# Will this change to a Trainium2 kernel pass its check?

The kernel runs 3 model parts in a row (bertl, mixerl, mpt1b) on the 8 cores of one Trainium2 chip. It is written with Tile and Bass and kept as a source tree under src/, which a build step joins into one file. The check builds it, runs it in the instruction-level simulator with the race detector on, and compares the outputs with a reference. The source before the change passes.

## The change

~~~diff
--- a/src/bertl/attention.py
+++ b/src/bertl/attention.py
@@ -11,23 +11,24 @@
     s.dve.wait(k.free[7])
 def project(k):
     flips = lambda tiles, dve: chain(*(inproj.flip_tile(k, j, dve) for j in tiles))
-    run(flips(range(3), True))
+    run(flips(range(4), True))
     columns(k)
     run(inproj.queries_keys(k, 0, 0, dve=True))
-    run(flips((3, 4), True))
+    run(flips((4, 5), True))
     run(inproj.queries_keys(k, 0, 320, dve=True))
     other = scores.both(k, 0, ((0, 4), (4, 1)))
-    weave(flips((5, 6, 7), False), other)
+    weave(flips((6, 7, 8), False), other)
     weave(inproj.queries_keys(k, 1, 0), other)
-    weave(flips((8, 9), False), other)
+    weave(flips((9,), False), other)
+    first = inproj.values(k, 0)
+    run(first, 1)
+    scores.rows(k)
+    weave(inproj.queries_keys(k, 1, 320), other)
     run(other)
+    run(first, 1)
     scores.rows(k)
-    last = inproj.queries_keys(k, 1, 320)
-    run(last, 3)
-    scores.rows(k)
-    run(last)
     other = scores.both(k, 1, ((0, 1), (1, 4)))
-    weave(inproj.values(k, 0), other)
+    weave(first, other, 2)
     scores.rows(k)
     weave(inproj.values(k, 1), other, 2)
     run(other)
--- a/src/bertl/loads.py
+++ b/src/bertl/loads.py
@@ -8,13 +8,12 @@
     k.stream.load(k.a[vecs], loads, queue)
 def head(k):
     a, ins, load, act = k.a, k.ins, k.stream.load, k.nc.scalar
+    vectors(k, "vecs0", VECS, act)
     for j in range(2 * BLOCK):
         load(a[f"x{j}"], [(a[f"x{j}"][:], ins["bertl_x"][j * 128 : (j + 1) * 128, :])], act if j == 1 else None)
         if j in (1, 2, 4):
             n = {1: "q", 2: "k", 4: "v"}[j]
             load(a["w" + n], [(a["w" + n][:], ins["bertl_w_" + n][:, :].rearrange("(p k) m -> p k m", k=8))], act)
-        if j == 3:
-            vectors(k, "vecs0", VECS, act)
     load(a["bv"], [(a["bv"][:], ins["bertl_b_v"][:].unsqueeze(0).broadcast_to([128, 128]))], act)
 def own_rows(k):
     a = k.a
--- a/src/bertl/plan.py
+++ b/src/bertl/plan.py
@@ -5,9 +5,9 @@
     "wo": (34816, (128, 8, 1024), BF, 0, 1),
     "hi": (34816, (96, 1024), BF, 2, 3),
     "lo": (36864, (96, 1024), BF, 2, 3),
-    "hidB": (38912, (128, 4, 4, 128), BF, 3, 4),
+    "hidB": (38912, (128, 4, 4, 128), BF, 3, 3),
     "wu": (51200, (128, 8, 512), BF, 0, 3),
-    "wd": (59392, (128, 4, 1024), BF, 0, 4),
+    "wd": (59392, (128, 4, 1024), BF, 0, 3),
     "recvA": (86016, (128, 8, 96), BF, 0, 1),
     "recvB": (87552, (128, 8, 64), BF, 0, 1),
     "y0B": (86016, (64, 1024), BF, 4, 5),
--- a/src/mixerl/plan.py
+++ b/src/mixerl/plan.py
@@ -13,8 +13,8 @@
     "h": (187904, (96, 1024), BF, 3, 3),
     "h1": (189952, (128, 4, 128), BF, 3, 3),
     "o2": (190976, (128, 6, 128), BF, 3, 3),
-    "n1": (196096, (96, 1024), BF, 3, 4),
-    "n1T": (203264, (128, 2, 8, 48), BF, 3, 4),
+    "n1": (196096, (96, 1024), BF, 3, 3),
+    "n1T": (206848, (128, 2, 8, 48), BF, 3, 4),
     "alln0": (88576, (128, 8, 8, 48), BF, 3, 4),
     "alln1": (94720, (128, 8, 8, 48), BF, 3, 4),
     "mhid0": (109056, (128, 4, 3, 128), BF, 4, 4),
--- a/src/mpt1b/plan.py
+++ b/src/mpt1b/plan.py
@@ -7,12 +7,13 @@
     "pn": (117248, (96, 1024), BF, 5, 5),
     "pnT": (119296, (128, 8, 32), BF, 5, 5),
 }
-for _i in range(4):
-    PLAN[f"pwd{_i}"] = (34816 + 8192 * _i, (128, 8, 512), BF, 5, 5)
+for _i, _at in enumerate((187904, 196096, 51200, 59392)):
+    PLAN[f"pwd{_i}"] = (_at, (128, 8, 512), BF, 4, 5)
 for _i in range(2):
     PLAN[f"pwu{_i}"] = (150016 + 16384 * _i, (128, 16, 512), BF, 2, 5)
 for _i in range(8):
     PLAN[f"prp{_i}"] = (100864 + 1024 * _i, (128, 512), BF, 5, 5)
     PLAN[f"ppart{_i}"] = (109056 + 1024 * _i, (128, 512), BF, 5, 5)
-    PLAN[f"y2_{_i}"] = (67584 + 1024 * _i, (16, 512), BF, 5, 5)
+for _i in range(2):
+    PLAN[f"y2_{_i}"] = (67584 + 4096 * _i, (16, 2048), BF, 5, 5)
 
--- a/src/mpt1b/rows.py
+++ b/src/mpt1b/rows.py
@@ -47,7 +47,7 @@
         full = s.pe.mark(nc.tensor.matmul(bank, lhsT=a["s16"][:], rhs=a[f"prp{i}"][:], start=False, stop=True))
         line = s.dve if i % 2 else s.act
         line.wait(full)
-        e = line.mark((nc.vector.tensor_copy if i % 2 else nc.scalar.copy)(out=a[f"y2_{i}"][:], in_=bank))
+        e = line.mark((nc.vector.tensor_copy if i % 2 else nc.scalar.copy)(out=a[f"y2_{g}"][:, 512 * n : 512 * n + 512], in_=bank))
         s.ends(full, a["ident"], a["y1"], a["s16"], a[f"prp{i}"])
-        s.ends(e, a[f"y2_{i}"], a.pairs[2 + i % 4 // 2])
+        s.ends(e, a[f"y2_{g}"], a.pairs[2 + i % 4 // 2])
 
--- a/src/schedule.py
+++ b/src/schedule.py
@@ -21,8 +21,7 @@
     k = Ctx(tc, ins, outs)
     k.a = Arena(tc.nc, plan_of([plan.PLAN, bertl_plan.PLAN, mixerl_plan.PLAN, mpt1b_plan.PLAN]))
     k.sems, k.stream = Sems(tc), stream.Stream(k)
-    k.every = [tc.nc.dram_tensor(f"every{i}", list(o.shape), BF) for i, o in enumerate(outs[:2])]
-    k.pieces = [tc.nc.dram_tensor(f"piece{i}", [128, 512], BF) for i in range(len(PIECES))]
+    k.every = [tc.nc.dram_tensor(f"every{i}", list(o.shape), BF) for i, o in enumerate(outs)]
     with tc.manual_schedule():
         tc.nc.scalar.preload_act_table_set("natural_log_exp_and_others")
         bertl_loads.head(k)
@@ -74,23 +73,21 @@
         rows.norm_b(k)
         for m in range(4):
             up(k, "wu", "allxA0", "hidA0", m, "bertl")
-            if m == 2:
-                k.stream.use(stream.HEAD)
-                k.stream.gate()
-                mpt1b_loads.up(k)
         rows.flip_b(k)
         link.gather(a["allxB"][:], a["x1TB"][:], "R p k t -> S p R k t")
         rows.keep(k, "A")
-        for j in range(3):
-            mlp.down(k, a["wd"], a["hidA0"], j, a[f"part{j}"])
+        up(k, "wu", "allxA1", "hidA1", 0, "bertl")
+        k.stream.use(stream.HEAD)
+        k.stream.gate()
+        mpt1b_loads.up(k)
+        for j in range(6):
+            mlp.down(k, a["wd"], a[f"hidA{j // 3}"], j % 3, a[f"part{j}"])
             send_part(k, link, f"rp{j}", f"part{j}")
-        for m in range(4):
-            up(k, "wu", "allxA1", "hidA1", m, "bertl")
-        for j in range(3, 6):
-            mlp.down(k, a["wd"], a["hidA1"], j - 3, a[f"part{j}"])
-            send_part(k, link, f"rp{j}", f"part{j}")
-        rows.keep(k, "B")
-        up(k, "wu", "allxB", "hidB", 0, "bertl")
+            if j < 3:
+                up(k, "wu", "allxA1", "hidA1", j + 1, "bertl")
+            if j == 4:
+                rows.keep(k, "B")
+                up(k, "wu", "allxB", "hidB", 0, "bertl")
         rows.add_up(k, "A", [0, 1, 2, 3, 4], residual=True)
         up(k, "wu", "allxB", "hidB", 1, "bertl")
         rows.add_up(k, "A", [5])
@@ -99,14 +96,16 @@
         link.scatter(a["ht"][:], a["h"][:], "R (j q) (S c) -> S (R q) j c", S=8, q=16)
         for m in range(2, 4):
             up(k, "wu", "allxB", "hidB", m, "bertl")
+        warm(k, 4, 0)
         for j in (6, 7):
             mlp.down(k, a["wd"], a["hidB"], j - 6, a[f"part{j}"])
-        warm(k, 18, 0)
+        warm(k, 14, 0)
         tokens.up(k)
         tokens.down(k)
         link.scatter(a["ot"][:], a["o2"][:], "R (S q) j c -> S (j q) (R c)", S=8, q=16)
         mlp.down(k, a["wd"], a["hidB"], 2, a["part8"])
-        warm(k, 18, 0)
+        mlp.down(k, a["wd"], a["hidB"], 3, a["part9"])
+        warm(k, 12, 0)
         channels.norm(k)
 def third_link(k):
     a = k.a
@@ -116,44 +115,44 @@
         for c in range(2):
             link.gather(a[f"alln{c}"][:], a["n1T"][:, c], "R p k t -> S p R k t", hold=True)
         channels.keep(k)
-        mlp.down(k, a["wd"], a["hidB"], 3, a["part9"])
-        warm(k, 10, 0)
+        warm(k, 16, 0)
         for j in range(6, 10):
             send_part(k, link, f"rp{j}", f"part{j}")
         rows_out(k, link, 0, 0, 6, a["y0A"][:])
         folds = iter(range(16))
-        for c in range(2):
-            for m in range(4):
-                up(k, "cwu", f"alln{c}", f"mhid{c}", m, "mixerl")
+        for m in range(4):
+            up(k, "cwu", "alln0", "mhid0", m, "mixerl")
+            mpt1b_rows.fold(k, next(folds))
+            if m == 1:
+                k.stream.gate()
+                mpt1b_loads.down(k)
+        up(k, "cwu", "alln1", "mhid1", 0, "mixerl")
+        for j in range(6):
+            mlp.down(k, a["cwd"], a[f"mhid{j // 3}"], j % 3, a[f"mpart{j}"])
+            send_part(k, link, f"mrp{j}", f"mpart{j}")
+            for _ in range(2):
                 mpt1b_rows.fold(k, next(folds))
-                if (c, m) == (0, 3):
-                    k.stream.gate()
-                    mpt1b_loads.down(k)
-            for j in range(3 * c, 3 * c + 3):
-                mlp.down(k, a["cwd"], a[f"mhid{c}"], j % 3, a[f"mpart{j}"])
-                send_part(k, link, f"mrp{j}", f"mpart{j}")
-                if j < 4:
-                    for _ in range(2):
-                        mpt1b_rows.fold(k, next(folds))
-                if j == 3:
-                    rows.add_up(k, "B", [6, 7, 8, 9])
-                if j == 4:
-                    channels.begin(k, 0, [0, 1, 2])
+            if j < 3:
+                up(k, "cwu", "alln1", "mhid1", j + 1, "mixerl")
+            if j == 3:
+                rows.add_up(k, "B", [6, 7, 8, 9])
+            if j == 4:
+                channels.begin(k, 0, [0, 1, 2])
         channels.finish(k, 0, [3], lambda made: mpt1b_rows.norm(k, made))
         rows.second_norm(k, "B")
 def fourth_link(k):
     a = k.a
-    every = [k.every[0][768:1280, :], k.every[1][:, :], *(p[:, :] for p in k.pieces)]
+    every = [k.every[0][768:1280, :], k.every[1][:, :], k.every[2][:, :]]
     with Link(k, "mpt", 19, [a[n][:] for n in ("palln", *(f"prp{i}" for i in range(8)))] + every) as link:
         mpt1b_rows.flip(k)
         link.gather(a["palln"][:], a["pnT"][:], "R p k t -> S p R k t", hold=True)
-        channels.finish(k, 1, [4, 5])
-        warm(k, 10, 0)
-        rows_out(k, link, 0, 6, 10, a["y0B"][:])
-        rows_out(k, link, 1, 0, 6, a["y1"][:])
+        warm(k, 16, 0)
         for m in range(8):
             mlp.up(k, a[f"pwu{m // 4}"], a["palln"], a["phid"], m, None, 0, wm=m % 4)
             if m == 1:
+                channels.finish(k, 1, [4, 5])
+                rows_out(k, link, 0, 6, 10, a["y0B"][:])
+                rows_out(k, link, 1, 0, 6, a["y1"][:])
                 k.stream.gate()
                 copy_out(k, 0, range(10))
                 copy_out(k, 1, range(6))
@@ -164,14 +163,18 @@
                 finish_piece(k, link, i - LAG)
         for i in range(len(PIECES) - LAG, len(PIECES)):
             finish_piece(k, link, i)
+def y2_rows(k, g, cols):
+    return (t[128 * g : 128 * g + 128, cols].rearrange("(j r q) c -> j r q c", r=8, q=8) for t in (k.every[2], k.outs[2]))
 def finish_piece(k, link, i):
     g, n = PIECES[i]
     mpt1b_rows.finish(k, i)
-    out = k.outs[2][128 * g : 128 * g + 128, 512 * n : 512 * n + 512]
-    dst, out = (t.rearrange("(j r q) c -> j r q c", r=8, q=8) for t in (k.pieces[i][:, :], out))
-    home.send(k, link, lambda r: dst[:, r], k.a[f"y2_{i}"][:])
-    with k.tc.If(k.pid == 0):
-        for j in range(2):
-            k.nc.sync.dma_start(out=out[j, 0], in_=k.a[f"y2_{i}"][8 * j : 8 * j + 8, :])
-            k.nc.sync.dma_start(out=out[j, 1:], in_=dst[j, 1:])
+    dst, _ = y2_rows(k, g, slice(512 * n, 512 * n + 512))
+    home.send(k, link, lambda r: dst[:, r], k.a[f"y2_{g}"][:, 512 * n : 512 * n + 512])
+    if n >= 2:
+        cols = slice(0, 1536) if n == 2 else slice(1536, 2048)
+        src, out = y2_rows(k, g, cols)
+        with k.tc.If(k.pid == 0):
+            for j in range(2):
+                k.nc.sync.dma_start(out=out[j, 0], in_=k.a[f"y2_{g}"][8 * j : 8 * j + 8, cols])
+                k.nc.sync.dma_start(out=out[j, 1:], in_=src[j, 1:])
 
~~~

## Review

The change itself moves memory offsets, link phases, load order and output copies. Which files make up src/?

~~~text
$ wc -l src/*
    1 src/NAME
   47 src/bertl/attention.py
    6 src/bertl/config.py
   70 src/bertl/inproj.py
   33 src/bertl/loads.py
   60 src/bertl/plan.py
   61 src/bertl/probs.py
  122 src/bertl/rows.py
   43 src/bertl/scores.py
  206 src/build.py
   37 src/common/arena.py
   39 src/common/consts.py
   16 src/common/ctx.py
   23 src/common/exchange.py
   27 src/common/flip.py
   15 src/common/home.py
   11 src/common/layout.py
   35 src/common/mlp.py
   27 src/common/norms.py
   10 src/common/order.py
   14 src/common/plan.py
   47 src/common/section.py
   42 src/common/stream.py
    9 src/common/warm.py
    6 src/main.py
   58 src/mixerl/channels.py
    6 src/mixerl/config.py
    7 src/mixerl/loads.py
   26 src/mixerl/plan.py
   41 src/mixerl/tokens.py
    3 src/mpt1b/config.py
    6 src/mpt1b/loads.py
   17 src/mpt1b/plan.py
   52 src/mpt1b/rows.py
  176 src/schedule.py
 1399 total
~~~

The listing shows src/common/arena.py at 37 lines, which likely places the tiles by the offsets of the plans. How does the arena allot memory, and what do the two last plan fields do?

~~~text
$ cat -n src/common/arena.py | sed -n '1,37p'
1	from src.common.ctx import BF, F32
2	BASE = 16512
3	SIZE = 212800
4	BYTES = {BF: 2, F32: 4}
5	def plan_of(layers):
6	    plan = {}
7	    for rows in layers:
8	        for name, row in rows.items():
9	            assert name not in plan, name
10	            plan[name] = row
11	    return plan
12	def check(plan):
13	    spans = []
14	    for name, (off, shape, dt, first, last) in plan.items():
15	        size = BYTES[dt]
16	        for n in shape[1:]:
17	            size *= n
18	        assert off % 32 == 0 and off + size <= SIZE, (name, off, size)
19	        spans.append((off, off + size, first, last, name))
20	    spans.sort()
21	    for i, (lo, hi, first, last, name) in enumerate(spans):
22	        for lo2, hi2, first2, last2, name2 in spans[i + 1 :]:
23	            if lo2 >= hi:
24	                break
25	            assert last < first2 or last2 < first, f"{name} [{lo}, {hi}) and {name2} [{lo2}, {hi2}) share bytes in one phase"
26	class Arena:
27	    def __init__(self, nc, plan):
28	        check(plan)
29	        self.nc, self.plan, self.placed = nc, plan, {}
30	        self.pairs = [nc.alloc_psum_tensor(f"pair{i}", [128, 2, 512], F32) for i in range(4)]
31	    def __getitem__(self, name):
32	        if name not in self.placed:
33	            off, shape, dt, _, _ = self.plan[name]
34	            self.placed[name] = self.nc.alloc_sbuf_tensor_at(name, list(shape), dt, offset=BASE + off)
35	        return self.placed[name]
36	    def bank(self, i):
37	        return self.pairs[i // 2][:, i % 2, :]
~~~

The listing shows src/bertl/plan.py at 60 lines, the largest of the plans the change edits. Which tiles lie at which offsets and in which phases for the first layer?

~~~text
$ cat -n src/bertl/plan.py | sed -n '1,60p'
1	from src.common.ctx import BF, F32
2	PLAN = {
3	    "part": (4384, (128, 10, 2, 2), F32, 0, 1),
4	    "bv": (4544, (128, 128), BF, 0, 0),
5	    "wo": (34816, (128, 8, 1024), BF, 0, 1),
6	    "hi": (34816, (96, 1024), BF, 2, 3),
7	    "lo": (36864, (96, 1024), BF, 2, 3),
8	    "hidB": (38912, (128, 4, 4, 128), BF, 3, 4),
9	    "wu": (51200, (128, 8, 512), BF, 0, 3),
10	    "wd": (59392, (128, 4, 1024), BF, 0, 4),
11	    "recvA": (86016, (128, 8, 96), BF, 0, 1),
12	    "recvB": (87552, (128, 8, 64), BF, 0, 1),
13	    "y0B": (86016, (64, 1024), BF, 4, 5),
14	    "allxA0": (88576, (128, 8, 8, 48), BF, 0, 2),
15	    "allxA1": (94720, (128, 8, 8, 48), BF, 0, 2),
16	    "allxB": (100864, (128, 8, 8, 64), BF, 1, 3),
17	    "xT0": (129536, (128, 8, 640), BF, 0, 0),
18	    "xT1": (139776, (128, 8, 640), BF, 0, 0),
19	    "s": (133632, (128, 1024), F32, 1, 2),
20	    "t": (137728, (128, 1024), F32, 1, 3),
21	    "s2": (141824, (128, 1024), F32, 1, 4),
22	    "x1TA": (145920, (128, 2, 8, 48), BF, 1, 1),
23	    "t2": (145920, (128, 1024), F32, 2, 4),
24	    "wq": (150016, (128, 8, 128), BF, 0, 0),
25	    "wk": (152064, (128, 8, 128), BF, 0, 0),
26	    "wv": (154112, (128, 8, 128), BF, 0, 0),
27	    "q0": (156160, (128, 1280), BF, 0, 1),
28	    "q1": (158720, (128, 1280), BF, 0, 1),
29	    "k0": (161280, (128, 1280), BF, 0, 1),
30	    "k1": (163840, (128, 1280), BF, 0, 1),
31	    "v": (168960, (128, 10, 256), BF, 0, 1),
32	    "nm": (174080, (128, 10, 128), BF, 0, 1),
33	    "mixA": (176640, (128, 8, 96), BF, 0, 1),
34	    "mixB": (178176, (128, 8, 64), BF, 0, 1),
35	    "xbA": (183808, (96, 1024), F32, 0, 1),
36	    "xbB": (187904, (64, 1024), F32, 0, 1),
37	    "xoA": (192000, (96, 1024), BF, 0, 0),
38	    "xoB": (194048, (64, 1024), BF, 0, 0),
39	    "nrmB": (192000, (64, 1024), BF, 1, 2),
40	    "nrmA": (196096, (96, 1024), BF, 1, 1),
41	    "r_bab": (198144, (96, 1024), F32, 0, 2),
42	    "x1TB": (202240, (128, 8, 64), BF, 2, 2),
43	    "hidA0": (203264, (128, 4, 3, 128), BF, 2, 2),
44	    "hidA1": (206336, (128, 4, 3, 128), BF, 2, 2),
45	    "y0A": (209408, (96, 1024), BF, 2, 4),
46	}
47	for _i, _n in enumerate(("bo", "ga", "ba", "gm", "bm", "bd")):
48	    PLAN["r_" + _n] = (67584 + 2048 * _i, (96, 1024), BF, 0, 4 if _n in ("gm", "bm") else 2)
49	for _i in range(4):
50	    PLAN[f"p{_i}"] = (109056 + 2048 * _i, (128, 2, 512), BF, 1, 1)
51	PLAN["ls"] = (117248, (128, 512), F32, 1, 1)
52	PLAN["rec"] = (119296, (128, 512), F32, 1, 1)
53	for _j in range(10):
54	    PLAN[f"x{_j}"] = (109056 + 2048 * _j, (128, 1024), BF, 0, 0)
55	for _j in range(6):
56	    PLAN[f"part{_j}"] = (109056 + 2048 * _j, (128, 1024), BF, 2, 3)
57	    PLAN[f"rp{_j}"] = (121344 + 2048 * _j, (128, 1024), BF, 1, 3)
58	for _j in range(4):
59	    PLAN[f"part{6 + _j}"] = (43008 + 2048 * _j, (128, 1024), BF, 3, 4)
60	    PLAN[f"rp{6 + _j}"] = (100864 + 2048 * _j, (128, 1024), BF, 4, 4)
~~~

The arena check refuses two tiles that share bytes when their phase spans overlap, on declared phases alone; the plan gives pwd tiles bytes of wu, wd, n1 and h. How are sections, semaphores and waits counted?

~~~text
$ cat -n src/common/section.py | sed -n '1,47p'
1	class Line:
2	    def __init__(self, section, eng, sem):
3	        self.section, self.eng, self.sem, self.n, self.seen = section, eng, sem, 0, {}
4	    def mark(self, inst):
5	        inst.then_inc(self.sem, 1)
6	        self.n += 1
7	        return self, self.n
8	    def wait(self, *marks):
9	        for m in marks:
10	            if isinstance(m, list):
11	                self.wait(*m)
12	            elif m is not None and m[0].section is self.section and self.seen.get(m[0], 0) < m[1]:
13	                self.eng.wait_ge(m[0].sem, m[1])
14	                self.seen[m[0]] = m[1]
15	    def last(self):
16	        return (self, self.n) if self.n else None
17	class Sems:
18	    def __init__(self, tc):
19	        names = ("pe", "act", "dve", "pool")
20	        self.sets = [{n: tc.alloc_semaphore(f"{n}_{i}") for n in names} for i in range(3)]
21	        self.turn = 0
22	    def take(self):
23	        self.turn += 1
24	        return self.sets[self.turn % len(self.sets)]
25	class Section:
26	    def __init__(self, k, name):
27	        self.k, self.name = k, name
28	    def __enter__(self):
29	        nc, sems = self.k.nc, self.k.sems.take()
30	        self.pe = Line(self, nc.tensor, sems["pe"])
31	        self.act = Line(self, nc.scalar, sems["act"])
32	        self.dve = Line(self, nc.vector, sems["dve"])
33	        self.pool = Line(self, nc.gpsimd, sems["pool"])
34	        self.done = {}
35	        self.k.s = self
36	        self.guard = self.k.tc.tile_critical(name=self.name, done=self.done)
37	        self.guard.__enter__()
38	        return self
39	    def ends(self, mark, *tensors):
40	        if mark[0].section is self:
41	            self.done.setdefault((mark[0].sem, mark[1]), []).extend(t[:] for t in tensors)
42	    def __exit__(self, *exc):
43	        if exc[0] is None:
44	            for line in (self.pe, self.act, self.dve, self.pool):
45	                if line.n:
46	                    self.done.setdefault((line.sem, line.n), [])
47	        return self.guard.__exit__(*exc)
~~~

The pwd loads rely on Tile to order them against wu, wd, n1 and h. Where do the docs speak of done lists and overlap?

~~~text
$ grep -rnE 'tile_critical|manual_schedule|overlap|acquire|shared_outs|block_collective' docs
(library or docs, not printed)
~~~

The diff showed h, h1, o2, n1 and alln, but not every row of the mixerl plan. What is the whole list of rows in the mixerl plan?

~~~text
$ grep -rnE . src/mixerl/plan.py
1:from src.common.ctx import BF, F32
2:PLAN = {
3:    "wtu": (6144, (128, 6, 512), BF, 0, 4),
4:    "wtd": (12288, (128, 4, 768), BF, 0, 4),
5:    "cwu": (18432, (128, 8, 512), BF, 0, 4),
6:    "cwd": (26624, (128, 4, 1024), BF, 0, 4),
7:    "r_gt": (79872, (96, 1024), BF, 0, 4),
8:    "r_bt": (81920, (96, 1024), BF, 0, 4),
9:    "r_bcd": (83968, (96, 1024), BF, 0, 4),
10:    "ht": (4544, (128, 6, 128), BF, 1, 3),
11:    "ot": (194048, (96, 1024), BF, 1, 3),
12:    "x1m": (183808, (96, 1024), F32, 3, 4),
13:    "h": (187904, (96, 1024), BF, 3, 3),
14:    "h1": (189952, (128, 4, 128), BF, 3, 3),
15:    "o2": (190976, (128, 6, 128), BF, 3, 3),
16:    "n1": (196096, (96, 1024), BF, 3, 4),
17:    "n1T": (203264, (128, 2, 8, 48), BF, 3, 4),
18:    "alln0": (88576, (128, 8, 8, 48), BF, 3, 4),
19:    "alln1": (94720, (128, 8, 8, 48), BF, 3, 4),
20:    "mhid0": (109056, (128, 4, 3, 128), BF, 4, 4),
21:    "mhid1": (112128, (128, 4, 3, 128), BF, 4, 4),
22:    "y1": (204800, (96, 1024), BF, 4, 5),
23:}
24:for _j, _at in enumerate((67584, 69632, 71680, 77824, 133632, 135680)):
25:    PLAN[f"mpart{_j}"] = (115200 + 2048 * _j, (128, 1024), BF, 4, 4)
26:    PLAN[f"mrp{_j}"] = (_at, (128, 1024), BF, 3, 4)
~~~

The plans showed y1 at 204800 to 206848, n1T's new place right above it, and ot at 194048 inside the new pwd0. How does attention weave its generators and waits?

~~~text
$ cat -n src/bertl/attention.py | sed -n '1,47p'
1	from itertools import chain
2	from src.bertl import inproj, probs, scores
3	from src.common.order import run, weave
4	from src.common.section import Section
5	def columns(k):
6	    nc, a, s = k.nc, k.a, k.s
7	    out = a.bank(7)[:, :22]
8	    s.dve.wait(s.pe.mark(nc.tensor.matmul(out, lhsT=a["vecs0"][:], rhs=a["ident"][:22, :22], start=True, stop=True)))
9	    k.free[7] = s.dve.mark(nc.vector.tensor_copy(out=a["cols0"][:], in_=out))
10	    s.act.wait(k.free[7])
11	    s.dve.wait(k.free[7])
12	def project(k):
13	    flips = lambda tiles, dve: chain(*(inproj.flip_tile(k, j, dve) for j in tiles))
14	    run(flips(range(3), True))
15	    columns(k)
16	    run(inproj.queries_keys(k, 0, 0, dve=True))
17	    run(flips((3, 4), True))
18	    run(inproj.queries_keys(k, 0, 320, dve=True))
19	    other = scores.both(k, 0, ((0, 4), (4, 1)))
20	    weave(flips((5, 6, 7), False), other)
21	    weave(inproj.queries_keys(k, 1, 0), other)
22	    weave(flips((8, 9), False), other)
23	    run(other)
24	    scores.rows(k)
25	    last = inproj.queries_keys(k, 1, 320)
26	    run(last, 3)
27	    scores.rows(k)
28	    run(last)
29	    other = scores.both(k, 1, ((0, 1), (1, 4)))
30	    weave(inproj.values(k, 0), other)
31	    scores.rows(k)
32	    weave(inproj.values(k, 1), other, 2)
33	    run(other)
34	def attention(k):
35	    a = k.a
36	    with Section(k, "attention") as s:
37	        project(k)
38	        steps = probs.pipeline(k)
39	        while next(steps) < 2:
40	            pass
41	        s.ends(s.dve.last(), a["mixA"])
42	        run(steps)
43	        names = [f"x{j}" for j in range(10)] + [f"p{i}" for i in range(4)]
44	        names += ["xT0", "xT1", "ident", "wq", "wk", "wv", "vecs0", "cols0", "q0", "q1", "k0", "k1", "v", "bv", "nm", "part", "ls", "rec"]
45	        for line in (s.pe, s.act, s.dve):
46	            s.ends(line.last(), *(a[n] for n in names), *a.pairs)
47	        s.ends(s.dve.last(), a["mixB"])
~~~

The change moves flips, queries_keys and values against one another, and the lines so far did not show their banks. Which banks, waits and marks does each generator step in inproj use?

~~~text
$ cat -n src/bertl/inproj.py | sed -n '1,70p'
1	from src.bertl.config import COL
2	from src.common.ctx import ACT, ALU
3	def flip_tile(k, j, dve=True):
4	    nc, a, s = k.nc, k.a, k.s
5	    x, out = a[f"x{j}"], a[f"xT{j // 5}"]
6	    c = slice(j % 5 * 128, (j % 5 + 1) * 128)
7	    k.xt_ready[j] = []
8	    for half in range(2):
9	        i = 2 * (j % 2) + half
10	        bank = a.bank(i)
11	        s.pe.wait(k.free[i])
12	        for n in range(4):
13	            f = 4 * half + n
14	            mm = nc.tensor.matmul(bank[:, n * 128 : (n + 1) * 128], lhsT=x[:, f::8], rhs=a["ident"][:], start=True, stop=True)
15	        full = s.pe.mark(mm)
16	        src, dst = bank.rearrange("p (n t) -> p n t", n=4), out[:, 4 * half : 4 * half + 4, c]
17	        if half and dve:
18	            s.dve.wait(full)
19	            k.free[i] = s.dve.mark(nc.vector.tensor_copy(out=dst, in_=src))
20	        else:
21	            s.act.wait(full)
22	            k.free[i] = s.act.mark(nc.scalar.copy(out=dst, in_=src))
23	        k.xt_ready[j].append(k.free[i])
24	        yield
25	def turn(k):
26	    k.turns += 1
27	    return 4 + k.turns % 2
28	def queries_keys(k, b, c0, dve=False):
29	    nc, a, s = k.nc, k.a, k.s
30	    cols = slice(b * 640 + c0, b * 640 + c0 + 320)
31	    for w, bias, out in (("wq", "b_q", "q"), ("wk", "b_k", "k")):
32	        i = turn(k)
33	        bank = a.bank(i)[:, :320]
34	        s.pe.wait(k.free[i], *(m for j in range(5 if c0 else 3) for m in k.xt_ready[5 * b + j]))
35	        for n in range(8):
36	            mm = nc.tensor.matmul(bank, lhsT=a[w][:, n, :], rhs=a[f"xT{b}"][:, n, c0 : c0 + 320], start=n == 0, stop=n == 7)
37	            if n in (2, 5):
38	                yield
39	        full = s.pe.mark(mm)
40	        for h in range(2):
41	            hp = slice(64 * h, 64 * h + 64)
42	            col = a["cols0"][hp, COL[bias] : COL[bias] + 1]
43	            line = s.dve if h and dve else s.act
44	            line.wait(full)
45	            if h and dve:
46	                inst = nc.vector.tensor_scalar(out=a[out + "1"][hp, cols], in0=bank[hp], scalar1=col, scalar2=None, op0=ALU.add)
47	            else:
48	                inst = nc.scalar.activation(out=a[f"{out}{h}"][hp, cols], in_=bank[hp], func=ACT.Identity, bias=col)
49	            k.qk_ready[b, h] = line.mark(inst)
50	        k.free[i] = [k.qk_ready[b, 0], k.qk_ready[b, 1]]
51	        yield
52	def values(k, b):
53	    nc, a, s = k.nc, k.a, k.s
54	    for t0, n in ((0, 4), (4, 1)):
55	        i = turn(k)
56	        bank = a.bank(i)
57	        s.pe.wait(k.free[i], *(m for j in range(5) for m in k.xt_ready[5 * b + j]))
58	        for t in range(n):
59	            for f in range(8):
60	                lhsT = a[f"xT{b}"][:, f, (t0 + t) * 128 : (t0 + t + 1) * 128]
61	                mm = nc.tensor.matmul(bank[:, t * 128 : (t + 1) * 128], lhsT=lhsT, rhs=a["wv"][:, f, :], start=f == 0, stop=f == 7)
62	            if t < n - 1:
63	                yield
64	        s.dve.wait(s.pe.mark(mm))
65	        src = bank[:, : n * 128].rearrange("p (t h e) -> p t h e", t=n, h=2)
66	        bias = a["bv"][:].rearrange("p (h e) -> p h e", h=2).unsqueeze(1).broadcast_to([128, n, 2, 64])
67	        dst = a["v"][:, 5 * b + t0 : 5 * b + t0 + n, :].rearrange("p t (x e) -> p t x e", x=4)[:, :, 0:4:3, :]
68	        k.free[i] = s.dve.mark(nc.vector.tensor_tensor(out=dst, in0=src, in1=bias, op=ALU.add))
69	        k.v_ready[b] = k.free[i]
70	        yield
~~~

The change calls scores.rows at other places than before and weaves queries_keys(k, 1, 320) with the steps of scores.both(k, 0). Which banks, tiles and free marks do the score steps take?

~~~text
$ cat -n src/bertl/scores.py | sed -n '1,43p'
1	from src.bertl.inproj import turn
2	from src.common.ctx import ALU, AX
3	def maxima(k, b, i0, n):
4	    nc, a, s = k.nc, k.a, k.s
5	    tiles = slice(5 * b + i0, 5 * b + i0 + n)
6	    keys = b * 640
7	    for i in range(n + 1):
8	        for h in range(2):
9	            bank = a.bank(6 + h)
10	            s.pe.wait(k.free[6 + h], k.qk_ready[b, h])
11	            for t in range(n) if i == n else (i,):
12	                lhsT = a[f"q{h}"][:, (5 * b + i0 + t) * 128 : (5 * b + i0 + t + 1) * 128]
13	                kh = a[f"k{h}"]
14	                out, rhs = (bank, kh[:, keys : keys + 512]) if i < n else (bank[:, t * 128 : (t + 1) * 128], kh[:, keys + 512 : keys + 640])
15	                mm = nc.tensor.matmul(out, lhsT=lhsT, rhs=rhs, start=True, stop=True)
16	            s.dve.wait(s.pe.mark(mm))
17	            if i < n:
18	                out, src = a["part"][:, 5 * b + i0 + i, 1 - h, 0:1], bank
19	            else:
20	                out, src = a["part"][:, tiles, 1 - h, 1], bank[:, : n * 128].rearrange("p (t r) -> p t r", t=n)
21	            k.free[6 + h] = s.dve.mark(nc.vector.tensor_reduce(out=out, in_=src, axis=AX.X, op=ALU.max))
22	            yield
23	    s.dve.wait(k.free[6], k.free[7])
24	    dst = a["nm"][:, tiles, :].rearrange("p t (h z) -> p t h z", h=2)[:, :, :, 0]
25	    neg = s.dve.mark(nc.vector.tensor_reduce(out=dst, in_=a["part"][:, tiles], axis=AX.X, op=ALU.max, negate=True))
26	    k.rows_due.append((b, i0, n, neg))
27	def rows(k, bank=None):
28	    nc, a, s = k.nc, k.a, k.s
29	    b, i0, n, neg = k.rows_due.pop(0)
30	    i = bank or turn(k)
31	    s.pe.wait(k.free[i], neg)
32	    for t in range(n):
33	        mm = nc.tensor.matmul(a.bank(i)[:, t * 128 : (t + 1) * 128], lhsT=a["nm"][:, 5 * b + i0 + t, :], rhs=a["ident"][:], start=True, stop=True)
34	    line, copy = (s.dve, nc.vector.tensor_copy) if bank else (s.act, nc.scalar.copy)
35	    line.wait(s.pe.mark(mm))
36	    cols = slice((5 * b + i0) * 128, (5 * b + i0 + n) * 128)
37	    copy(out=a["q0"][64:65, cols], in_=a.bank(i)[64:65, : n * 128])
38	    k.free[i] = line.mark(copy(out=a["q1"][0:1, cols], in_=a.bank(i)[0:1, : n * 128]))
39	    for t in range(5 * b + i0, 5 * b + i0 + n):
40	        k.row_ready[t] = k.free[i]
41	def both(k, b, parts):
42	    for i0, n in parts:
43	        yield from maxima(k, b, i0, n)
~~~

The grep pointed to docs/trainium-docs/programming-models/02-tile.md, lines 118 to 194, on sections, aliases and listed semaphores. What does Tile order in a section, and what does it leave to the kernel?

~~~text
$ cat -n docs/trainium-docs/programming-models/02-tile.md | sed -n '116,194p'
(library or docs, not printed)
~~~

The pages on Tile leave it to the kernel to order the instructions of one section's body against each other. inproj lines 25 to 27 and 52 to 70 showed values holding one turn bank across the yields at line 63 and setting k.free for it only later, at line 68, while rows and queries_keys also take turn. How far do run(first, 1) and weave advance a generator?

~~~text
$ cat -n src/common/order.py | sed -n '1,10p'
1	_END = object()
2	def run(steps, n=None):
3	    while n is None or n > 0:
4	        if next(steps, _END) is _END:
5	            return
6	        if n is not None:
7	            n -= 1
8	def weave(steps, other, ratio=1):
9	    while next(steps, _END) is not _END:
10	        run(other, ratio)
~~~

run(first, 1) stops values after its tile 0 with its bank unmarked, so two turns later queries_keys takes that bank again. turn returns 4 plus k.turns modulo 2, so parity decides which bank values, queries_keys and rows called without a bank get. The start value of turns and k.free was not shown; what does the context class set for both?

~~~text
$ cat -n src/common/ctx.py | sed -n '1,16p'
1	from concourse import mybir
2	BF = mybir.dt.bfloat16
3	F32 = mybir.dt.float32
4	I32 = mybir.dt.int32
5	ACT = mybir.ActivationFunctionType
6	ALU = mybir.AluOpType
7	AX = mybir.AxisListType
8	class Ctx:
9	    def __init__(self, tc, ins, outs):
10	        self.tc, self.nc, self.ins, self.outs = tc, tc.nc, ins, outs
11	        self.a = self.sems = self.stream = self.pid = self.s = None
12	        self.free = [None] * 8
13	        self.turns = self.pair_turn = self.p_turn = self.unit = 0
14	        self.p_free = [None] * 4
15	        self.xt_ready, self.qk_ready, self.v_ready, self.row_ready, self.rows_due = {}, {}, {}, {}, []
16	        self.summed = self.rec_free = None
~~~

Ctx starts turns at 0, so values takes bank 5, and queries_keys takes bank 5 again while values is open. Link entry waits and DRAM slices in every[2] stay open.

## Verdict

1. The change starts values(k, 0), advances it one step, then calls rows and queries_keys(1, 320) before it continues. Before, every values call ran with no other turn user inside.
2. turn (inproj 25-27) alternates banks 5 and 4 from turns = 0 (ctx 13). Three queries_keys calls take turns 1 to 6. values takes turn 7, bank 5; rows turn 8, bank 4; q turn 9, bank 5; k turn 10, bank 4.
3. run(first, 1) stops at the yield after tile 0 (inproj 62-63); values sets k.free[5] for this bank only later, at line 68. So q's wait at line 34 sees the old mark, and q overwrites tile 0 in columns 0-319.
4. ACT reads bank 5 for q (lines 43-49). The second run(first, 1) makes PE write columns 128-255 of bank 5 with no wait, as line 57 ran earlier. None of PE's waits in between reaches q's copies: the last ACT mark among them is that of rows, older than those copies, and DVE does not wait for them. Ordering two instructions of one section's body is left to the kernel. This write and ACT's read are unordered.
5. Turn 11 then puts rows in bank 5 as well, so v would be wrong too; the race likely comes first.
6. Moved pwd, n1T, y2 and wd uses: the printed plan rows do not clash. Link entry waits and every[2] slices were not read and stay open, weighing less.

Forecast: data race.

## The check

~~~text
tile_stack_bertl_mixerl_mpt1b.py: 33 modules, 1231 lines
E   concourse.bass_interp.WorkerRaceCondition: Worker process crashed during simulation: 1 (exit code 1), 2 (exit code 1), 3 (exit code 1), 4 (exit code 1), 5 (exit code 1), 6 (exit code 1), 7 (exit code 1), 8 (exit code 1)
E   Worker 1 raised bass_rust.PsumBankConflict: PSUM bank conflict (core 0): PE WRITE(pair2) and the earlier Activation READ(pair2) both use PSUM bank 5, partitions 0-31, and nothing orders them: the earlier instruction is Activation instruction #35 and engine PE is only synchronized with Activation instructions through #34. Two engines may not access one 2048-byte PSUM bank within the same 32-partition quadrant at the same time, reads included and whether or not their bytes overlap (here partitions 0-63 on Activation and 0-127 on PE): the bank is one single-ported RAM per partition and the hardware does not arbitrate. On trn2 the NEFF runs to completion and NRT reports TRAINIUM_NC_ERROR_TYPE_PSUM_COLLISION (NRT_EXEC_COMPLETED_WITH_ERR, code 1004), a colliding read can return corrupted data and a colliding Activation or DVE write is mostly dropped; measured for every pairing of a PE write, an Activation read or write and a DVE read or write in one block, clean across quadrants and across banks. Order the two with a semaphore wait, or put them on different banks. (neuron-cc's schedule
E   Prior Instruction I-721 : ACT Activation wait:S[pe_1]>=43 out=[dt.bfloat16@timed_kernel/q0_184_set+960:[[1280, 64], [1, 320]]] in=[dt.float32@pair2_set+512:[[1024, 64], [1, 320]], dt.float32@timed_kernel/cols0_463_set:[[22, 64], [1, 1]], 1, 0] func=ActivationFunctionType.Identity  update:S[act_1]++1 layer=timed_kernel
E   Current Instruction I-735 :  PE Matmult out=[dt.float32@pair2_set+640:[[1024, 128], [1, 128]]] in=[dt.bfloat16@timed_kernel/wv_141_set:[[1024, 128], [1, 128]], dt.bfloat16@timed_kernel/xT0_408_set+128:[[5120, 128], [1, 128]]] start_tensor_calc=True stop_tensor_calc=False tile_size=(128, 128) tile_position=(0, 0)  layer=timed_kernel
E   Prior READ AP: PhysicalAccessPattern(ap=[[1024, 64], [1, 320]], offset=512, dtype=dt.float32, dynamic_ap_info=None, memref='pair2', memsetref='pair2_set', shape_register=None, bass_ap=None)
E   Current WRITE AP: PhysicalAccessPattern(ap=[[1024, 128], [1, 128]], offset=640, dtype=dt.float32, dynamic_ap_info=None, memref='pair2', memsetref='pair2_set', shape_register=None, bass_ap=None)
E   Prior Instruction Traceback:
E     File "test_sim_stack_bertl_mixerl_mpt1b.py", line 1161, in test_tile_stack_bertl_mixerl_mpt1b
E       _rtest()
E     File "test_sim_stack_bertl_mixerl_mpt1b.py", line 867, in test_tile_stack_bertl_mixerl_mpt1b
E       _ret = tile_stack_bertl_mixerl_mpt1b_kernel(tc, ins, outs)
E     File "src/main.py:6, in tile_stack_bertl_mixerl_mpt1b_kernel
E       schedule__run(tc, ins, outs)
E     File "src/schedule.py:35, in schedule__run
E       schedule__first_link(k)
E     File "src/schedule.py:60, in schedule__first_link
E       bertl_attention__attention(k)
E     File "src/bertl/attention.py:38, in bertl_attention__attention
E       bertl_attention__project(k)
E     File "src/bertl/attention.py:26, in bertl_attention__project
E       common_order__weave(bertl_inproj__queries_keys(k, 1, 320), other)
E     File "src/common/order.py:9, in common_order__weave
E       while next(steps, common_order___END) is not common_order___END:
E     File "src/bertl/inproj.py:48, in bertl_inproj__queries_keys
E       inst = nc.scalar.activation(out=a[f"{out}{h}"][hp, cols], in_=bank[hp], func=common_ctx__ACT.Identity, bias=col)
E   Current Instruction Traceback:
E     File "test_sim_stack_bertl_mixerl_mpt1b.py", line 1161, in test_tile_stack_bertl_mixerl_mpt1b
E       _rtest()
E     File "test_sim_stack_bertl_mixerl_mpt1b.py", line 867, in test_tile_stack_bertl_mixerl_mpt1b
E       _ret = tile_stack_bertl_mixerl_mpt1b_kernel(tc, ins, outs)
E     File "src/main.py:6, in tile_stack_bertl_mixerl_mpt1b_kernel
E       schedule__run(tc, ins, outs)
E     File "src/schedule.py:35, in schedule__run
E       schedule__first_link(k)
E     File "src/schedule.py:60, in schedule__first_link
E       bertl_attention__attention(k)
E     File "src/bertl/attention.py:38, in bertl_attention__attention
E       bertl_attention__project(k)
E     File "src/bertl/attention.py:28, in bertl_attention__project
E       common_order__run(first, 1)
...
E       if next(steps, common_order___END) is common_order___END:
E     File "src/bertl/inproj.py:61, in bertl_inproj__values
E       mm = nc.tensor.matmul(bank[:, t * 128 : (t + 1) * 128], lhsT=lhsT, rhs=a["wv"][:, f, :], start=f == 0, stop=f == 7)
E   (The other workers' errors are in this exception's `raised`, and on stderr.)
1 failed
~~~

## Finding the cause

The check reported the predicted conflict: PE instruction I-735 of values against ACT instruction I-721 of queries_keys in bank 5. A free bank for the held tile is the likely cure; which banks does probs wait on before its first writes, so that bank 0 can be judged?

~~~text
$ cat -n src/bertl/probs.py | sed -n '1,61p'
1	from src.bertl.scores import rows
2	from src.common.ctx import ACT, ALU
3	LAG = 2
4	CHUNKS = ((0, 0, 3, "A", 0, 2), (0, 3, 2, "A", 3, 1), (1, 0, 1, "A", 5, 0), (1, 1, 4, "B", 0, 0))
5	def score(k, c, r):
6	    nc, a, s = k.nc, k.a, k.s
7	    b, t0, n = CHUNKS[c][:3]
8	    w = n * 128
9	    cols = slice((5 * b + t0) * 128, (5 * b + t0 + n) * 128)
10	    keys = slice((5 * b + r) * 128, (5 * b + r + 1) * 128)
11	    i = k.pair_turn = (k.pair_turn + 1) % 2
12	    slot = k.p_turn = (k.p_turn + 1) % 4
13	    s.pe.wait(k.free[2 * i], *(k.row_ready[5 * b + t] for t in range(t0, t0 + n)))
14	    for h in range(2):
15	        mm = nc.tensor.matmul(a.pairs[i][:, h, :w], lhsT=a[f"k{h}"][:, keys], rhs=a[f"q{h}"][:, cols], start=True, stop=True)
16	    s.act.wait(s.pe.mark(mm), k.p_free[slot])
17	    e = s.act.mark(nc.scalar.activation(out=a[f"p{slot}"][:, :, :w], in_=a.pairs[i][:, :, :w], func=ACT.Exp, scale=0.125))
18	    k.free[2 * i] = k.free[2 * i + 1] = e
19	    return e, slot
20	def add(k, c, r, e, slot):
21	    nc, a, s = k.nc, k.a, k.s
22	    b, _, n = CHUNKS[c][:3]
23	    w, bank = n * 128, 4 + 2 * (c % 2)
24	    s.pe.wait(e, k.free[bank], k.free[bank + 1], k.v_ready[b])
25	    for h in range(2):
26	        lhsT = a["v"][:, 5 * b + r, 128 * h : 128 * h + 128]
27	        mm = nc.tensor.matmul(a.bank(bank + h)[:, :w], lhsT=lhsT, rhs=a[f"p{slot}"][:, h, :w], start=r == 0, stop=r == 4)
28	    k.p_free[slot] = k.summed = s.pe.mark(mm)
29	def divide(k, c):
30	    nc, a, s = k.nc, k.a, k.s
31	    _, _, n, group, m0, _ = CHUNKS[c]
32	    w, bank = n * 128, 4 + 2 * (c % 2)
33	    b0, b1, ls, rec = a.bank(bank)[:, :w], a.bank(bank + 1)[:, :w], a["ls"][:, :w], a["rec"][:, :w]
34	    s.act.wait(k.summed, k.rec_free)
35	    nc.scalar.activation(out=ls[0:64], in_=b0[64:128], func=ACT.Ln)
36	    s.act.wait(s.act.mark(nc.scalar.activation(out=ls[64:128], in_=b1[0:64], func=ACT.Ln)))
37	    e = s.act.mark(nc.scalar.activation(out=rec, in_=ls, func=ACT.Exp, scale=-1.0))
38	    view = "p (j s q) -> p j s q"
39	    out = a["mix" + group][:].rearrange("p s (j q) -> p j s q", q=16)[:, m0 : m0 + n]
40	    s.dve.wait(e)
41	    for h, src in enumerate((b0, b1)):
42	        hp = slice(64 * h, 64 * h + 64)
43	        i0, i1 = (x[hp].rearrange(view, s=8, q=16) for x in (src, rec))
44	        k.free[bank + h] = k.rec_free = s.dve.mark(nc.vector.tensor_tensor(out=out[hp], in0=i0, in1=i1, op=ALU.mult))
45	def pipeline(k):
46	    steps = [(c, r) for c in range(len(CHUNKS)) for r in range(5)]
47	    made, due, done = [], {}, -1
48	    for i in range(len(steps) + LAG):
49	        if i < len(steps):
50	            made.append(score(k, *steps[i]))
51	        if i >= LAG:
52	            c, r = steps[i - LAG]
53	            add(k, c, r, *made[i - LAG])
54	            if r == 4:
55	                due[i + CHUNKS[c][5]] = c
56	        if i == 1:
57	            rows(k, bank=6)
58	        if i in due:
59	            done = due[i]
60	            divide(k, done)
61	        yield done
~~~

The conflict came up when the second run(first, 1) resumed values in the bank it had held since the first. Do the changed attention lines leave a later step of first beside any other turn user?

~~~text
$ cat -n src/bertl/attention.py | sed -n '12,36p'
12	def project(k):
13	    flips = lambda tiles, dve: chain(*(inproj.flip_tile(k, j, dve) for j in tiles))
14	    run(flips(range(4), True))
15	    columns(k)
16	    run(inproj.queries_keys(k, 0, 0, dve=True))
17	    run(flips((4, 5), True))
18	    run(inproj.queries_keys(k, 0, 320, dve=True))
19	    other = scores.both(k, 0, ((0, 4), (4, 1)))
20	    weave(flips((6, 7, 8), False), other)
21	    weave(inproj.queries_keys(k, 1, 0), other)
22	    weave(flips((9,), False), other)
23	    first = inproj.values(k, 0)
24	    run(first, 1)
25	    scores.rows(k)
26	    weave(inproj.queries_keys(k, 1, 320), other)
27	    run(other)
28	    run(first, 1)
29	    scores.rows(k)
30	    other = scores.both(k, 1, ((0, 1), (1, 4)))
31	    weave(first, other, 2)
32	    scores.rows(k)
33	    weave(inproj.values(k, 1), other, 2)
34	    run(other)
35	def attention(k):
36	    a = k.a
~~~

probs line 13 waits for k.free[0] and the row marks before it writes pair 0, and attention lines 28 to 34 leave first beside maxima steps and one rows. The flips of tiles 6 to 9 end before values starts, so bank 0 can hold it. The question is whether the check then passes.

The message names PE writing bank 5 (values, inproj line 61, from attention line 28) against ACT instruction #35 reading bank 5 (queries_keys line 48, from attention line 26), with PE synchronized through #34. The change set this off at attention line 24: run(first, 1) stops values after tile 0 in the bank of turn 7, bank 5, with k.free[5] not yet set anew. rows takes turn 8, bank 4, and queries_keys turn 9, bank 5 again, so q overwrites tile 0. When values resumes, its wait at line 57 lies behind it, so PE writes tile 1 while ACT may still read q. The cure gives this held part bank 0, which the flips have left and whose k.free[0] values waits for and sets anew.

~~~diff
--- a/src/bertl/inproj.py
+++ b/src/bertl/inproj.py
@@ -52,7 +52,7 @@
 def values(k, b):
     nc, a, s = k.nc, k.a, k.s
     for t0, n in ((0, 4), (4, 1)):
-        i = turn(k)
+        i = turn(k) if b or t0 else 0
         bank = a.bank(i)
         s.pe.wait(k.free[i], *(m for j in range(5) for m in k.xt_ready[5 * b + j]))
         for t in range(n):
~~~

The conflict in bank 5 should go away: values keeps tile 0 to tile 3 of batch 0 in bank 0, while rows and queries_keys alternate on banks 4 and 5 with their own waits. The check likely passes, unless the moved loads, links or the grouped y2 copies hide a second fault that the first run did not reach.

~~~text
tile_stack_bertl_mixerl_mpt1b.py: 33 modules, 1231 lines
Relative error of output 0 in the simulator: 3.111e-03
Relative error of output 1 in the simulator: 4.529e-03
Relative error of output 2 in the simulator: 5.299e-03
1 passed
~~~

## Why

In src/bertl/attention.py the change advances values(k, 0) one step and then calls rows and queries_keys. In src/bertl/inproj.py turn alternates banks 5 and 4, so the paused values holds bank 5, rows takes bank 4, and q takes bank 5 again. values sets k.free after its last tile of a bank, and its own wait lies before the first. On resuming, PE wrote bank 5 unordered with ACT's read for q: the run raised PsumBankConflict, naming both instructions. With that part of values in bank 0 the check passed.

The conflict came where values paused in a turn bank while rows and queries_keys drew from turn; before, only scores.both steps, which take no turn, ran between its steps, and in the passing version the part held across those calls lay in bank 0.

Read before the verdict: src/common/arena.py:1-37, src/bertl/plan.py:1-60, src/common/section.py:1-47, src/bertl/attention.py:1-47, src/bertl/inproj.py:1-70, src/bertl/scores.py:1-43, docs/trainium-docs/programming-models/02-tile.md:116-194, src/common/order.py:1-10, src/common/ctx.py:1-16.
